# Will this change to a Trainium2 kernel pass its check?

The kernel runs 3 model parts in a row (glmedge, zamba, falcon3) on the 8 cores of one Trainium2 chip. It is written with Tile and Bass and kept as a source tree under src/, which a build step joins into one file. The check builds it, runs it in the instruction-level simulator with the race detector on, and compares the outputs with a reference. The source before the change passes.

## The change

~~~diff
--- a/src/common/arena.py
+++ b/src/common/arena.py
@@ -19,9 +19,21 @@
         return self.tensors[name]
     def __getitem__(self, name):
         return self.tensors[name]
+class Bank:
+    def __init__(self, k, name, handle):
+        self.k, self.name = k, name
+        self.f32, self.bf = handle[:], handle[:].bitcast(BF)
+    def free(self, *marks):
+        self.k.last(self.name, *marks)
 class Ring:
-    def __init__(self, banks):
-        self.banks, self.turn = banks, 0
+    def __init__(self, k, banks):
+        self.k, self.banks, self.turn = k, banks, 0
+    def hold(self, lane):
+        handle = self.banks[self.turn % len(self.banks)]
+        self.turn += 1
+        self.k.now.used[handle.name] = handle[:]
+        lane.wait(*self.k.now.ends.get(handle.name, ()))
+        return Bank(self.k, handle.name, handle)
     def take(self, dtype=F32):
         bank = self.banks[self.turn % len(self.banks)]
         self.turn += 1
--- a/src/common/ctx.py
+++ b/src/common/ctx.py
@@ -1,13 +1,21 @@
 from src.common.arena import Arena, Ring
+from src.common.lanes import Lane
 class Ctx:
     def __init__(self, tc, ins, outs, stack):
         nc = tc.nc
         self.tc, self.nc, self.ins, self.outs, self.stack = tc, nc, ins, outs, stack
-        self.pe, self.act, self.dve, self.pool, self.sp = nc.tensor, nc.scalar, nc.vector, nc.gpsimd, nc.sync
+        engines = (nc.tensor, nc.scalar, nc.vector, nc.gpsimd)
+        self.lanes = [Lane(tc, eng, name) for eng, name in zip(engines, ("pe", "act", "dve", "pool"))]
+        self.pe, self.act, self.dve, self.pool = self.lanes
+        self.sp, self.now = nc.sync, None
         self.arena = Arena(nc, stack)
-        self.mm = Ring(self.arena.banks[0:4])
-        self.tr = Ring(self.arena.banks[4:6])
-        self.sm = Ring(self.arena.banks[6:8])
+        self.mm = Ring(self, self.arena.banks[0:4])
+        self.tr = Ring(self, self.arena.banks[4:6])
+        self.sm = Ring(self, self.arena.banks[6:8])
     def t(self, name):
+        if self.now:
+            self.now.used[name] = self.arena[name][:]
         return self.arena[name]
+    def last(self, name, *marks):
+        self.now.ends[name] = marks
 
--- /dev/null
+++ b/src/common/lanes.py
@@ -0,0 +1,40 @@
+from contextlib import contextmanager
+class Lane:
+    def __init__(self, tc, eng, name):
+        self.eng, self.sem = eng, tc.alloc_semaphore(name)
+        self.start()
+    def __getattr__(self, name):
+        return getattr(self.eng, name)
+    def start(self):
+        self.count, self.seen = 0, {}
+    def tick(self, inst):
+        inst.then_inc(self.sem, 1)
+        self.count += 1
+        return self, self.count
+    def wait(self, *marks):
+        for lane, count in filter(None, marks):
+            if self.seen.get(id(lane), 0) < count:
+                self.eng.wait_ge(lane.sem, count)
+                self.seen[id(lane)] = count
+class Section:
+    def __init__(self):
+        self.used, self.ends, self.marks = {}, {}, {}
+    def post(self, name, *marks):
+        self.marks[name] = marks
+    def get(self, name):
+        return self.marks.get(name, ())
+@contextmanager
+def section(k, name):
+    for lane in k.lanes:
+        lane.start()
+    done, k.now = {}, Section()
+    with k.tc.tile_critical(name=name, done=done):
+        yield k.now
+        full = [(lane, lane.count) for lane in k.lanes if lane.count]
+        for lane, count in full:
+            done[lane.sem, count] = []
+        for tensor, whole in k.now.used.items():
+            for lane, count in k.now.ends.get(tensor, full):
+                done.setdefault((lane.sem, count), []).append(whole)
+    k.now = None
+
--- a/src/common/norms.py
+++ b/src/common/norms.py
@@ -1,10 +1,18 @@
 from src.common.types import ALU, ACTF, F32, X
 def squares(k, out, src):
     junk = k.t("junk" if src.shape[1] <= 512 else "wide")
-    k.act.activation(junk[0 : src.shape[0], 0 : src.shape[1]], src, ACTF.Square, accum_out=out)
-def rstd(k, out, ss, width, eps):
-    k.dve.tensor_scalar(out, ss, 1.0 / width, eps, ALU.mult, ALU.add)
-    k.pool.tensor_tensor(out, out, k.t("mhalf")[0 : out.shape[0], 0 : out.shape[1]], ALU.pow)
+    inst = k.act.activation(junk[0 : src.shape[0], 0 : src.shape[1]], src, ACTF.Square, accum_out=out)
+    return k.act.tick(inst) if k.now else None
+def rstd(k, out, ss, width, eps, *marks):
+    half = k.t("mhalf")[0 : out.shape[0], 0 : out.shape[1]]
+    if not k.now:
+        k.dve.tensor_scalar(out, ss, 1.0 / width, eps, ALU.mult, ALU.add)
+        k.pool.tensor_tensor(out, out, half, ALU.pow)
+        return None
+    k.dve.wait(*marks)
+    mean = k.dve.tick(k.dve.tensor_scalar(out, ss, 1.0 / width, eps, ALU.mult, ALU.add))
+    k.pool.wait(mean)
+    return k.pool.tick(k.pool.tensor_tensor(out, out, half, ALU.pow))
 def gathered(k, out, received):
     k.dve.reduce_sum(out, received.bitcast(F32).rearrange("p r o -> p (r o)"), X)
 
--- a/src/glmedge/attend.py
+++ b/src/glmedge/attend.py
@@ -1,30 +1,54 @@
-from src.common import exchange
-from src.common.types import ACTF, ALU, BF, P, X
+from src.common.types import ACTF, ALU, P, X
 from src.glmedge import config as c
-def attend(k, b):
-    t, qkT, st = k.t, k.t("qkT"), k.t("stat")
-    n = (b + 1) * P
-    prob, probn, probT = t("prob"), t("probn"), t("probT")
+def scores(k, b):
+    t, now, qkT, st = k.t, k.now, k.t("qkT"), k.t("stat")
+    n, prob, probn = (b + 1) * P, k.t("prob"), k.t("probn")
     top, neg, tot, inv = (st[:, o : o + 2] for o in (16, 18, 20, 22))
-    scores = [k.sm.take()[:, 0:n] for _ in range(2)]
-    for h, s in enumerate(scores):
+    banks = [k.sm.hold(k.pe) for _ in range(2)]
+    k.pe.wait(*now.get(f"qkT{b}"))
+    for h, bank in enumerate(banks):
+        s = bank.f32[:, 0:n]
         k.pe.matmul(s, lhsT=qkT[:, h, b, :], rhs=qkT[:, 2, 0 : b + 1, :], start=True, stop=False)
-        k.pe.matmul(s[:, b * P : n], lhsT=t("ident")[:], rhs=t("cbias")[:], start=False, stop=True)
-        k.dve.reduce_max(top[:, h : h + 1], s, X)
-    k.dve.tensor_scalar(neg, top, -c.SCALE, None, ALU.mult)
-    for h, s in enumerate(scores):
-        k.act.activation(prob[:, h, 0:n], s, ACTF.Exp, bias=neg[:, h : h + 1], scale=c.SCALE, accum_out=tot[:, h : h + 1])
-    k.dve.reciprocal(inv, tot)
-    flip = k.tr.take(BF)[:, 0 : 6 * P].rearrange("p (h r t) -> p h r t", h=2, r=3)
+        full = k.pe.tick(k.pe.matmul(s[:, b * P : n], lhsT=t("ident")[:], rhs=t("cbias")[:], start=False, stop=True))
+        k.dve.wait(full, *now.get("softmax over"))
+        high = k.dve.tick(k.dve.reduce_max(top[:, h : h + 1], s, X))
+    k.dve.wait(high)
+    negated = k.dve.tick(k.dve.tensor_scalar(neg, top, -c.SCALE, None, ALU.mult))
+    k.act.wait(negated, *now.get("softmax over"))
+    for h, bank in enumerate(banks):
+        exp = k.act.tick(k.act.activation(prob[:, h, 0:n], bank.f32[:, 0:n], ACTF.Exp, bias=neg[:, h : h + 1], scale=c.SCALE, accum_out=tot[:, h : h + 1]))
+        bank.free(exp)
+    k.dve.wait(exp)
+    over = k.dve.tick(k.dve.reciprocal(inv, tot))
+    k.dve.wait(over, *now.get("probn read"))
     for h in range(2):
-        k.dve.tensor_scalar(probn[:, h, 0:n], prob[:, h, 0:n], inv[:, h : h + 1], None, ALU.mult)
-        for r in range(b + 1):
-            k.pe.transpose(flip[:, h, r, :], probn[:, h, r * P : (r + 1) * P], t("ident")[:])
-    k.act.copy(probT[:, :, 0 : b + 1, :], flip[:, :, 0 : b + 1, :])
-    mix = k.sm.take()[:, 0:256].rearrange("p (h t) -> p h t", h=2)
+        scaled = k.dve.tick(k.dve.tensor_scalar(probn[:, h, 0:n], prob[:, h, 0:n], inv[:, h : h + 1], None, ALU.mult))
+    now.post("softmax over", scaled)
+    now.post("probn", scaled)
+def turn(k, b):
+    bank, probn = k.tr.hold(k.pe), k.t("probn")
+    flip = bank.bf[:, 0 : 6 * P].rearrange("p (h r t) -> p h r t", h=2, r=3)
+    k.pe.wait(*k.now.get("probn"))
     for h in range(2):
         for r in range(b + 1):
-            k.pe.matmul(mix[:, h, :], lhsT=t("v1")[:, r, :], rhs=probT[:, h, r, :], start=r == 0, stop=r == b)
-    k.act.copy(t(f"mixs{b}")[:], mix)
-    exchange.gather(k, t(f"mixg{b}")[:].rearrange("p r h t -> p r (h t)"), t(f"mixs{b}")[:].rearrange("p h t -> p (h t)"))
+            last = k.pe.transpose(flip[:, h, r, :], probn[:, h, r * P : (r + 1) * P], k.t("ident")[:])
+    full = k.pe.tick(last)
+    k.now.post("probn read", full)
+    k.act.wait(full, *k.now.get("probT read"))
+    ready = k.act.tick(k.act.copy(k.t("probT")[:, :, 0 : b + 1, :], flip[:, :, 0 : b + 1, :]))
+    bank.free(ready)
+    k.now.post("probT", ready)
+def mix(k, b):
+    t, bank, probT = k.t, k.mm.hold(k.pe), k.t("probT")
+    mixed = bank.f32[:, 0:256].rearrange("p (h t) -> p h t", h=2)
+    k.pe.wait(*k.now.get("probT"), *k.now.get(f"v1{b}"))
+    for h in range(2):
+        for r in range(b + 1):
+            mm = k.pe.matmul(mixed[:, h, :], lhsT=t("v1")[:, r, :], rhs=probT[:, h, r, :], start=r == 0, stop=r == b)
+    full = k.pe.tick(mm)
+    k.now.post("probT read", full)
+    k.act.wait(full)
+    ready = k.act.tick(k.act.copy(t(f"mixs{b}")[:], mixed))
+    bank.free(ready)
+    k.last(f"mixs{b}", ready)
 
--- a/src/glmedge/enter.py
+++ b/src/glmedge/enter.py
@@ -1,16 +1,22 @@
 from src.common import norms
-from src.common.types import ALU, BF, P
+from src.common.types import ALU, P
 from src.glmedge import config as c
-def enter(k, b):
+def stats(k, b):
     x, stat = k.t(f"in{b}")[:], k.t("stat")
-    norms.squares(k, stat[:, b : b + 1], x)
-    norms.rstd(k, stat[:, 3 + b : 4 + b], stat[:, b : b + 1], c.D, c.EPS)
-    hT = k.t(f"hT{b % 2}")
+    ready = norms.squares(k, stat[:, b : b + 1], x)
+    k.now.post(f"r1{b}", norms.rstd(k, stat[:, 3 + b : 4 + b], stat[:, b : b + 1], c.D, c.EPS, ready))
+def columns(k, b):
+    x, hT = k.t(f"in{b}")[:], k.t(f"hT{b % 2}")
     for h in range(2):
-        bank = k.tr.take(BF)
+        bank = k.tr.hold(k.pe)
         for i in range(8):
             ch = 8 * h + i
-            k.pe.transpose(bank[:, i * P : (i + 1) * P], x[:, ch * P : (ch + 1) * P], k.t("ident")[:])
+            flip = k.pe.transpose(bank.bf[:, i * P : (i + 1) * P], x[:, ch * P : (ch + 1) * P], k.t("ident")[:])
+        full = k.pe.tick(flip)
         g = k.t("gains")[:, 8 * h : 8 * h + 8].unsqueeze(2).broadcast_to([P, 8, P])
-        k.dve.tensor_tensor(hT[:, 8 * h : 8 * h + 8, :], bank.rearrange("p (i t) -> p i t", t=P), g, ALU.mult)
+        k.dve.wait(full, *k.now.get(f"hT{b % 2} read"))
+        ready = k.dve.tick(k.dve.tensor_tensor(hT[:, 8 * h : 8 * h + 8, :], bank.bf.rearrange("p (i t) -> p i t", t=P), g, ALU.mult))
+        bank.free(ready)
+        k.now.post(f"hT{b % 2} half{h}", ready)
+    k.last(f"in{b}", full, *k.now.get(f"r1{b}"))
 
--- a/src/glmedge/plan.py
+++ b/src/glmedge/plan.py
@@ -9,7 +9,7 @@
         a.place(f"wu{i}", m.W_U + i * 12288, [P, c.CHUNKS, 384])
     a.place("wd", m.W_D, [P, c.FCH, c.D])
     for b in range(c.BLOCKS):
-        a.place(f"in{b}", m.A1 + b * 4096, [P, c.D])
+        a.place(f"in{b}", m.W_D + b * 4096, [P, c.D])
         a.place(f"recv{b}", m.A1 + b * 4352, [P, 8, c.SLICE])
         a.place(f"mixg{b}", m.A3 + b * 4096, [P, 8, 2, P])
         a.place(f"x1g{b}", m.A4 + b * 4352, [P, 8, 272])
@@ -45,5 +45,5 @@
     a.place("sin1", s + 2976, [P, 3, 32])
     a.place("cos2", m.A9 + 1024, [P, 3, 64])
     a.place("junk", m.A9, [P, 512])
-    a.place("wide", m.W_U1, [P, c.D])
+    a.place("wide", m.A4 + 8704, [P, c.D])
 
--- a/src/glmedge/qkv.py
+++ b/src/glmedge/qkv.py
@@ -1,29 +1,50 @@
-from src.common.types import ACTF, ALU, BF, P
+from src.common.types import ACTF, ALU, P
 from src.glmedge import config as c
-def qkv(k, b):
+def products(k, b):
     t, hT, w = k.t, k.t(f"hT{b % 2}"), k.t("wqkv")
-    bank = k.mm.take()
+    bank = k.mm.hold(k.pe)
     for ch in range(c.CHUNKS):
-        k.pe.matmul(bank, lhsT=hT[:, ch, :], rhs=w[:, ch, :], start=ch == 0, stop=ch == c.CHUNKS - 1)
+        if ch % 8 == 0:
+            k.pe.wait(*k.now.get(f"hT{b % 2} half{ch // 8}"))
+        mm = k.pe.matmul(bank.f32, lhsT=hT[:, ch, :], rhs=w[:, ch, :], start=ch == 0, stop=ch == c.CHUNKS - 1)
+    full = k.pe.tick(mm)
+    k.now.post(f"hT{b % 2} read", full)
+    k.last("wqkv", full)
     r = t("stat")[:, 3 + b : 4 + b]
-    k.act.activation(t("v1")[:, b, :], bank[:, 384:512], ACTF.Copy, scale=r)
-    heads, qkb = bank[:, 0:384].rearrange("p (h e) -> p h e", h=3), t("qkb")
-    k.act.activation(qkb[:, :, 64:128], heads[:, :, 64:128], ACTF.Copy, scale=r)
-    turn(k, qkb[:, :, 0:64], heads[:, :, 0:64], r, t("cos2")[:, b, :], t("sin1")[:, b, :])
-    flip = k.tr.take(BF)
-    for h in range(3):
-        k.pe.transpose(flip[:, h * P : (h + 1) * P], qkb[:, h, :], t("ident")[:])
-    k.act.copy(t("qkT")[:, :, b, :], flip[:, 0:384].rearrange("p (h t) -> p h t", h=3))
+    k.act.wait(full, *k.now.get(f"r1{b}"), *k.now.get("qkb read"))
+    heads, qkb = bank.f32[:, 0:384].rearrange("p (h e) -> p h e", h=3), t("qkb")
+    plain = k.act.tick(k.act.activation(qkb[:, :, 64:128], heads[:, :, 64:128], ACTF.Copy, scale=r))
+    v = k.act.tick(k.act.activation(t("v1")[:, b, :], bank.f32[:, 384:512], ACTF.Copy, scale=r))
+    k.now.post(f"v1{b}", v)
+    k.dve.wait(full, *k.now.get(f"r1{b}"), *k.now.get("qkb read"))
+    read, turned = turn(k, qkb[:, :, 0:64], heads[:, :, 0:64], r, t("cos2")[:, b, :], t("sin1")[:, b, :])
+    k.now.post("qkb ready", plain, turned)
+    bank.free(v, read)
 def turn(k, out, src, r, cos, sin):
     rot1, rot2 = k.t("rot1")[:], k.t("rot2")[:]
     pairs = lambda a: a.rearrange("p h (i two) -> p h i two", two=2)
     wide = lambda a: a.unsqueeze(1).broadcast_to([P, 3, 32])
     stt = k.dve.scalar_tensor_tensor
+    k.dve.wait(*k.now.get("rot read"))
     stt(rot1, src, r, cos.unsqueeze(1).broadcast_to([P, 3, 64]), ALU.mult, ALU.mult)
     stt(rot2[:, :, :, 0], pairs(src)[:, :, :, 1], r, wide(sin), ALU.mult, ALU.mult)
-    stt(rot2[:, :, :, 1], pairs(src)[:, :, :, 0], r, wide(sin), ALU.mult, ALU.mult)
+    read = k.dve.tick(stt(rot2[:, :, :, 1], pairs(src)[:, :, :, 0], r, wide(sin), ALU.mult, ALU.mult))
+    k.dve.wait(read)
     k.dve.tensor_tensor(pairs(out)[:, :, :, 0], pairs(rot1)[:, :, :, 0], rot2[:, :, :, 0], ALU.subtract)
-    k.dve.tensor_tensor(pairs(out)[:, :, :, 1], pairs(rot1)[:, :, :, 1], rot2[:, :, :, 1], ALU.add)
+    done = k.dve.tick(k.dve.tensor_tensor(pairs(out)[:, :, :, 1], pairs(rot1)[:, :, :, 1], rot2[:, :, :, 1], ALU.add))
+    k.now.post("rot read", done)
+    return read, done
+def columns(k, b):
+    bank, qkb = k.tr.hold(k.pe), k.t("qkb")
+    k.pe.wait(*k.now.get("qkb ready"))
+    for h in range(3):
+        flip = k.pe.transpose(bank.bf[:, h * P : (h + 1) * P], qkb[:, h, :], k.t("ident")[:])
+    full = k.pe.tick(flip)
+    k.now.post("qkb read", full)
+    k.act.wait(full)
+    ready = k.act.tick(k.act.copy(k.t("qkT")[:, :, b, :], bank.bf[:, 0:384].rearrange("p (h t) -> p h t", h=3)))
+    bank.free(ready)
+    k.now.post(f"qkT{b}", ready)
 def double(k):
     for i in range(2):
         k.pool.tensor_copy(k.t("cos2")[:].rearrange("p b (i two) -> p b i two", two=2)[:, :, :, i], k.t("cos1")[:])
--- a/src/schedule.py
+++ b/src/schedule.py
@@ -1,5 +1,6 @@
-from src.common import consts
+from src.common import consts, exchange
 from src.common import plan as m
+from src.common.lanes import section
 from src.common.types import BF
 from src.falcon3 import attend as attend3
 from src.falcon3 import hand, keys
@@ -30,11 +31,18 @@
     for b in range(3):
         k.pool.memset(k.t(f"pay{b}")[:], 0.0)
         k.pool.memset(k.t(f"pay2{b}")[:], 0.0)
+    with section(k, "attention"):
+        for b in range(3):
+            enter.stats(k, b)
+            enter.columns(k, b)
+            qkv.products(k, b)
+            qkv.columns(k, b)
+        for b in range(3):
+            attend.scores(k, b)
+            attend.turn(k, b)
+            attend.mix(k, b)
     for b in range(3):
-        enter.enter(k, b)
-        qkv.qkv(k, b)
-    for b in range(3):
-        attend.attend(k, b)
+        exchange.gather(k, k.t(f"mixg{b}")[:].rearrange("p r h t -> p r (h t)"), k.t(f"mixs{b}")[:].rearrange("p h t -> p (h t)"))
     for b in range(3):
         project.project(k, b)
     for b in range(3):
~~~

## Review

No result has been printed yet; the diff moves attention into one critical section with hand-written semaphore waits and moves the tiles in0 to in2 and wide. This read asks how src/schedule.py orders the loads, the attention steps and the later steps around that section.

~~~text
$ cat -n src/schedule.py | sed -n '1,80p'
1	from src.common import consts
2	from src.common import plan as m
3	from src.common.types import BF
4	from src.falcon3 import attend as attend3
5	from src.falcon3 import hand, keys
6	from src.falcon3 import load as load3
7	from src.falcon3 import out as out3
8	from src.falcon3 import plan as plan3
9	from src.falcon3 import qkv as qkv3
10	from src.falcon3 import setup as setup3
11	from src.glmedge import attend, down, enter, ffn, load, project, qkv
12	from src.glmedge import plan as plan1
13	from src.zamba import gate, inproj, scan, setup, steps, taps
14	from src.zamba import load as load2
15	from src.zamba import plan as plan2
16	def run(k):
17	    nc = k.nc
18	    consts.place(k, m.CONST)
19	    plan1.place(k.arena)
20	    plan2.place(k.arena)
21	    plan3.place(k.arena)
22	    k.y = [[nc.dram_tensor(f"y{layer}_{b}", [128, 8, 256], BF)[:] for b in range(3)] for layer in range(2)]
23	    k.sp_id, k.pool_id = k.sp.partition_id(), k.pool.partition_id()
24	    with nc.allow_non_contiguous_dma(reason="small constants"):
25	        for dst, src in [*load.inputs(k), *load2.constants(k), *load.weights(k)]:
26	            k.sp.dma_start(out=dst, in_=src)
27	    consts.build(k)
28	    consts.columns(k, k.t("gains")[:, 0:26], k.t("graw"), 26)
29	    qkv.double(k)
30	    for b in range(3):
31	        k.pool.memset(k.t(f"pay{b}")[:], 0.0)
32	        k.pool.memset(k.t(f"pay2{b}")[:], 0.0)
33	    for b in range(3):
34	        enter.enter(k, b)
35	        qkv.qkv(k, b)
36	    for b in range(3):
37	        attend.attend(k, b)
38	    for b in range(3):
39	        project.project(k, b)
40	    for b in range(3):
41	        ffn.ffn(k, b)
42	        down.down(k, b)
43	    for b in range(3):
44	        down.leave(k, b)
45	    setup.start(k)
46	    with nc.allow_non_contiguous_dma(reason="narrow columns"):
47	        for dst, src in load2.weights(k):
48	            k.sp.dma_start(out=dst, in_=src)
49	    for b in range(3):
50	        inproj.inproj(k, b)
51	        taps.taps(k, b)
52	        steps.steps(k, b)
53	        gate.gate(k, b, scan.scan(k, b))
54	        gate.out(k, b)
55	    for b in range(3):
56	        gate.leave(k, b)
57	    setup3.start(k)
58	    with nc.allow_non_contiguous_dma(reason="small constants"):
59	        for dst, src in [*load3.constants(k), *load3.weights(k)]:
60	            k.sp.dma_start(out=dst, in_=src)
61	    for piece in range(4):
62	        keys.keys(k, piece)
63	    hand.hand(k)
64	    qkv3.qkv(k)
65	    qkv3.columns(k)
66	    attend3.softmax(k, attend3.scores(k))
67	    attend3.mix(k)
68	    out3.out(k)
~~~

The result showed the loads at lines 24 to 26, constants at 27 to 29, memsets at 30 to 32, then enter, qkv and attend. This read asks which offsets src/glmedge/plan.py gives in0 to in2, wd, wide and their neighbours.

~~~text
$ cat -n src/glmedge/plan.py | sed -n '1,60p'
1	from src.common import plan as m
2	from src.common.types import F32, P
3	from src.glmedge import config as c
4	def place(a):
5	    a.place("wqkv", m.W_QKV, [P, c.CHUNKS, c.QKV])
6	    a.place("wo1", m.W_O1, [P, c.CHUNKS, c.SLICE])
7	    for i in range(2):
8	        a.place(f"wg{i}", m.W_G + i * 12288, [P, c.CHUNKS, 384])
9	        a.place(f"wu{i}", m.W_U + i * 12288, [P, c.CHUNKS, 384])
10	    a.place("wd", m.W_D, [P, c.FCH, c.D])
11	    for b in range(c.BLOCKS):
12	        a.place(f"in{b}", m.A1 + b * 4096, [P, c.D])
13	        a.place(f"recv{b}", m.A1 + b * 4352, [P, 8, c.SLICE])
14	        a.place(f"mixg{b}", m.A3 + b * 4096, [P, 8, 2, P])
15	        a.place(f"x1g{b}", m.A4 + b * 4352, [P, 8, 272])
16	        a.place(f"mixs{b}", m.A8 + b * 512, [P, 2, P])
17	        a.place(f"pay{b}", m.A8 + 1536 + b * 544, [P, 272])
18	    for i in range(2):
19	        a.place(f"hT{i}", m.A2 + i * 4096, [P, c.CHUNKS, P])
20	        a.place(f"part{i}", m.A2 + i * 4352, [P, 8, c.SLICE])
21	        a.place(f"sil{i}", m.A6 + i * 768, [P, 384])
22	        a.place(f"hid{i}", m.A6 + 1536 + i * 1536, [P, c.FF])
23	        a.place(f"hidT{i}", m.A6 + 4608 + i * 1536, [P, c.FCH, P])
24	    o = m.A5
25	    a.place("qkT", o, [P, 3, 3, P])
26	    a.place("v1", o + 2304, [P, 3, P])
27	    a.place("qkb", o + 3072, [P, 3, P])
28	    a.place("rot1", o + 3840, [P, 3, 64], F32)
29	    a.place("rot2", o + 4608, [P, 3, 32, 2], F32)
30	    a.place("prob", o + 5376, [P, 2, 384], F32)
31	    a.place("probn", o + 8448, [P, 2, 384])
32	    a.place("probT", o + 9984, [P, 2, 3, P])
33	    a.place("x_sl", m.A7, [P, 3, c.SLICE])
34	    a.place("res1", m.A7 + 1536, [P, 3, c.SLICE], F32)
35	    a.place("res2", m.A7 + 4608, [P, 3, c.SLICE])
36	    s = m.A8 + 3168
37	    a.place("stat", s, [P, 64], F32)
38	    a.place("xb", s + 256, [P, c.SLICE])
39	    a.place("gains", s + 768, [P, 32], F32)
40	    for b in range(3):
41	        a.place(f"pay2{b}", s + 896 + b * 544, [P, 272])
42	        a.place(f"x2g{b}", m.A3 + b * 4352, [P, 8, 272])
43	    a.place("graw", s + 2528, [32, P])
44	    a.place("cos1", s + 2784, [P, 3, 32])
45	    a.place("sin1", s + 2976, [P, 3, 32])
46	    a.place("cos2", m.A9 + 1024, [P, 3, 64])
47	    a.place("junk", m.A9, [P, 512])
48	    a.place("wide", m.W_U1, [P, c.D])
~~~

The base names in src/glmedge/plan.py come from src/common/plan.py. This grep asks what every base such as W_D, A1, A4 and A9 equals.

~~~text
$ grep -rnE . src/common/plan.py
1:W_QKV, W_O1, W_G, W_U, W_D, W_U1, W_U2 = 0, 16384, 24576, 49152, 73728, 98304, 114688
2:W_Z2, W_O2, W_3, W_O3 = W_QKV, W_G, W_G + 16384, W_U1
3:CACHE_V, CACHE_K, KT_A = W_D, W_O1, W_D + 16384
4:CONST = 119296
5:A1 = CONST + 12288
6:A2 = A1 + 13056
7:A3 = A2 + 8704
8:A4 = A3 + 13056
9:A5 = A4 + 13056
10:A6 = A5 + 11520
11:A7 = A6 + 7680
12:A8 = A7 + 6144
13:A9 = A8 + 6336
14:END = 212_800
~~~

The bases gave W_D = 73728 and W_U1 = 98304. This read asks in which order src/glmedge/load.py loads inputs and weights, wd among them, since the diff puts in0 to in2 at W_D.

~~~text
$ cat -n src/glmedge/load.py | sed -n '1,50p'
1	from concourse import bass
2	from src.common.loads import rows
3	from src.glmedge import config as c
4	def inputs(k):
5	    t, i = k.t, k.ins
6	    for b in range(c.BLOCKS):
7	        yield t(f"in{b}")[:], i["glmedge_x"][b * 128 : (b + 1) * 128, :]
8	    yield t("cos1")[:], rows(i["glmedge_cos"])
9	    yield t("sin1")[:], rows(i["glmedge_sin"])
10	    graw = t("graw")
11	    yield graw[0:16, :], i["glmedge_g_a"].rearrange("(k p) -> k p", p=128)
12	    yield graw[16:18, :], i["glmedge_g_m"].rearrange("(k p) -> k p", p=128)
13	    yield graw[18:20, :], i["zamba_g_a"].rearrange("(k p) -> k p", p=128)
14	    yield graw[20:22, :], i["falcon3_g_a"].rearrange("(k p) -> k p", p=128)
15	    yield graw[22:26, :], i["zamba_g_o"].rearrange("(k p) -> k p", p=128)
16	    yield t("x_sl")[:], rows(i["glmedge_x"][:, bass.ds(k.sp_id * 256, 256)])
17	def weights(k):
18	    t, i = k.t, k.ins
19	    w = t("wqkv")
20	    for h in range(2):
21	        ch = slice(8 * h, 8 * h + 8)
22	        yield w[:, ch, 0:256], rows(i["glmedge_w_q"])[:, ch, :]
23	        yield w[:, ch, 256:384], rows(i["glmedge_w_k"])[:, ch, :]
24	        yield w[:, ch, 384:512], rows(i["glmedge_w_v"])[:, ch, :]
25	    yield t("wo1")[:], rows(i["glmedge_w_o"])
26	    for n in range(2):
27	        cols = slice(384 * n, 384 * n + 384)
28	        yield t(f"wg{n}")[:], rows(i["glmedge_w_gate"])[:, :, cols]
29	        yield t(f"wu{n}")[:], rows(i["glmedge_w_up"])[:, :, cols]
30	    for n in range(2):
31	        cols = slice(1024 * n, 1024 * n + 1024)
32	        yield t("wd")[:, :, cols], rows(i["glmedge_w_down"])[:, :, cols]
~~~

load.py lines 6 to 7 load in0 to in2 and lines 30 to 32 then load wd, so at W_D the later wd load may overwrite the inputs before the section reads them. This read asks how src/common/arena.py makes tiles and what it does on overlap.

~~~text
$ cat -n src/common/arena.py | sed -n '1,60p'
1	from concourse import mybir
2	from src.common.types import BF, F32, P
3	KB = 1024
4	BASE, SIZE = 16512, 212_800
5	class Arena:
6	    def __init__(self, nc, stack):
7	        self.nc, self.tensors, self.spans = nc, {}, {}
8	        left = nc._sbuf_addr_for_side("left")
9	        stack.enter_context(nc.sbuf_tensor("arena", [P, BASE - left + SIZE], mybir.dt.uint8))
10	        self.banks = [nc.alloc_psum_tensor(f"bank{i}", [P, 512], F32) for i in range(8)]
11	    def place(self, name, offset, shape, dtype=BF):
12	        size = 4 if dtype == F32 else 2
13	        for n in shape[1:]:
14	            size *= n
15	        assert offset % 32 == 0 and offset + size <= SIZE, (name, offset, size)
16	        assert name not in self.tensors, name
17	        self.spans[name] = (offset, offset + size)
18	        self.tensors[name] = self.nc.alloc_sbuf_tensor_at(name, list(shape), dtype, offset=BASE + offset)
19	        return self.tensors[name]
20	    def __getitem__(self, name):
21	        return self.tensors[name]
22	class Ring:
23	    def __init__(self, banks):
24	        self.banks, self.turn = banks, 0
25	    def take(self, dtype=F32):
26	        bank = self.banks[self.turn % len(self.banks)]
27	        self.turn += 1
28	        return bank[:] if dtype == F32 else bank[:].bitcast(dtype)
~~~

arena.place asserts alignment, end and a new name, records the span and calls alloc_sbuf_tensor_at, without an overlap test (lines 11 to 19). The placements show wd sized by c.FCH and c.D and the inputs by c.D. This grep asks what values src/glmedge/config.py gives them.

~~~text
$ grep -rnE = src/glmedge/config.py
1:D, TOKENS, BLOCKS = 2048, 384, 3
2:CHUNKS = D // 128
3:SLICE = D // 8
4:HEADS, HD, ROT = 2, 128, 64
5:QKV = HEADS * HD + 2 * HD
6:FF = 6144 // 8
7:FCH = FF // 128
8:EPS = 1e-6
9:SCALE = 0.088388348
~~~

FCH is 6 and D is 2048, so wd spans 73728 to 73728 + 6 x 2048 x 2 = 98304 and covers in0 to in2. This grep asks where overlapping raw SBUF tensors are handled.

~~~text
$ grep -rnE 'alloc_sbuf_tensor_at|another tensor|overwritten by|stale (read|bytes|tensor)|read of (bytes|memory)|now belongs|last written (by|through)' lib/concourse
(library or docs, not printed)
~~~

The Tile library pages may also tell how overlapping placed tensors behave. This grep asks where docs speak of placed tensors that overlap and of reads the simulator refuses.

~~~text
$ grep -rnE 'sbuf_tensor_at|overlap|uninitiali[sz]ed|unwritten|another tensor|stale' docs
(library or docs, not printed)
~~~

The greps pointed to lib/concourse/bass_interp_rust.pyi lines 461 to 462 for raising on bytes last written through another tensor, and to docs/trainium-docs/programming-models/02-tile.md line 154 for aliases at section edges. This read asks which entry and exit orders the page gives a section with done.

~~~text
$ cat -n docs/trainium-docs/programming-models/02-tile.md | sed -n '130,172p'
(library or docs, not printed)
~~~

For a section with done, the page (02-tile.md lines 153 to 154) says that Tile holds a body's instruction until prior work on the tensors which that instruction uses is done, and that tensors placed by alloc_sbuf_tensor_at on common bytes under different names are aliases: in ordinary code, and between such code and a body, Tile orders their accesses as if they overlapped in one tensor. The earlier grep pointed to lib/concourse/bass_interp_rust.pyi lines 461 to 462. This read asks what the simulator does with a read of bytes that another tensor wrote last.

~~~text
$ cat -n lib/concourse/bass_interp_rust.pyi | sed -n '450,480p'
(library or docs, not printed)
~~~

By the simulator stub, a read of bytes another tensor wrote last raises while the read check is on, and its lines 461 to 462 give that check a default of on. The changed wide tile lies at A4 + 8704. This read asks which other tiles src/zamba/plan.py places there and where its constants lie, since the constants load before the section.

~~~text
$ cat -n src/zamba/plan.py | sed -n '1,38p'
1	from src.common import plan as m
2	from src.common.types import F32, P
3	from src.zamba import config as c
4	def place(a):
5	    a.place("wv2", m.W_U1, [P, c.CHUNKS, c.VAL])
6	    a.place("ws2", m.W_U2, [P, c.CHUNKS, 136])
7	    a.place("wz2", m.W_Z2, [P, c.CHUNKS, c.VAL])
8	    a.place("wo2", m.W_O2, [P, c.OCH, c.D])
9	    o = m.CONST + 3328
10	    a.place("taps", o, [P, c.TAPS, c.WIDE])
11	    a.place("rows", o + 5120, [P, 3, 8])
12	    a.place("dtb", o + 5184, [P, 8], F32)
13	    a.place("decay", o + 5216, [P, 8], F32)
14	    a.place("skip", o + 5248, [P, 8], F32)
15	    a.place("m", o + 5376, [P, c.VAL], F32)
16	    a.place("mb", o + 7424, [P, c.VAL])
17	    a.place("link", o + 8448, [P, P])
18	    for i in range(2):
19	        a.place(f"tapped{i}", m.A4 + i * 5120, [P, c.TAPS, c.WIDE])
20	        a.place(f"fade{i}", m.A5 + i * 2048, [P, 8, P])
21	        a.place(f"mask{i}", m.A5 + 4096 + i * 2048, [P, 8, P])
22	        a.place(f"u{i}", m.A6 + i * 1280, [P, c.WIDE])
23	        a.place(f"sz{i}", m.A6 + 3584 + i * 1024, [P, c.VAL])
24	        a.place(f"part2{i}", m.A2 + i * 4352, [P, 8, 272])
25	    for b in range(c.BLOCKS):
26	        a.place(f"recv2{b}", m.A1 + b * 4352, [P, 8, 272])
27	    a.place("pgT", m.A4 + 10240, [64, 2, 3, P])
28	    a.place("runT", m.A4 + 11776, [72, 3, P])
29	    a.place("vdt", m.A5 + 8192, [P, 3, 8, 64])
30	    a.place("val", m.A6 + 2560, [P, c.VAL])
31	    a.place("vskip", m.A6 + 5632, [P, c.VAL], F32)
32	    a.place("mT", m.A7, [P, c.OCH, P])
33	    a.place("step", m.A7 + 1024, [P, 16, 8], F32)
34	    a.place("res3", m.A7 + 1536, [P, 3, 256])
35	    a.place("dsp", m.A9 + 1024, [P, 3, 24])
36	    a.place("rsp", m.A9 + 1184, [P, 72])
37	    a.place("pg", m.A7 + 3072, [P, P])
~~~

src/zamba/plan.py places tapped1, pgT and runT on bytes of wide, and its base o is CONST + 3328. This read asks whether any early load of constants in src/zamba/load.py writes within 73728 to 98304 or over the new place of wide.

~~~text
$ cat -n src/zamba/load.py | sed -n '1,20p'
1	from concourse import bass
2	from src.common.loads import rows
3	from src.zamba import config as c
4	def constants(k):
5	    t, i, pid = k.t, k.ins, k.sp_id
6	    taps, rw = t("taps"), t("rows")
7	    for first, base, offset, n in ((0, 0, pid * 512, 512), (512, 4096, pid // 2 * 64, 64), (576, 4352, pid // 2 * 64, 64)):
8	        yield taps[:, :, first : first + n], i["zamba_taps"][:, bass.ds(offset + base, n)].partition_broadcast(128)
9	    for j, name in enumerate(("dt_bias", "a_log", "skip")):
10	        yield rw[:, j, :], i[f"zamba_{name}"][:].partition_broadcast(128)
11	def weights(k):
12	    t, i, pid = k.t, k.ins, k.sp_id
13	    u = i["zamba_w_u"]
14	    yield t("wv2")[:], rows(u[:, bass.ds(pid * 512, 512)])
15	    yield t("ws2")[:, :, 0:64], rows(u[:, bass.ds(pid // 2 * 64 + 4096, 64)])
16	    yield t("ws2")[:, :, 64:128], rows(u[:, bass.ds(pid // 2 * 64 + 4352, 64)])
17	    yield t("ws2")[:, :, 128:136], rows(i["zamba_w_dt"])
18	    yield t("wz2")[:], rows(i["zamba_w_z"])
19	    yield t("wo2")[:], rows(i["zamba_w_o"])
~~~

The early constants of src/zamba/load.py lie from CONST + 3328 on, elsewhere; the simulator stub showed the read check defaulting to on. The question left is what the check of the changed kernel prints.

## Verdict

1. The change moves in0 to in2 from A1 to W_D + b * 4096, moves wide to A4 + 8704, and puts attention into a tile_critical section with done and hand-written waits.
2. src/glmedge/plan.py line 10 places wd at W_D = 73728. Its size is 6 x 2048 x 2 = 24576 bytes, so it ends at 98304. The three inputs take 3 x 4096 = 12288 bytes and end at 86016, wholly inside wd.
3. src/schedule.py lines 24 to 26 issue the inputs (load.py line 7) and then the weights, wd included (load.py lines 30 to 32), before the section. The diff leaves that order alone.
4. Before, the inputs at A1 lay outside wd. Now Tile's alias rule likely orders the input load, then the wd load, then the section's reads. Each wait is kept, but in the wrong order for the data: stats and columns read in0 after wd has replaced it. The simulator stub says such a read raises by default.
5. wide spans A4 + 8704 to A4 + 12800, inside A4's 13056 bytes. It shares bytes with x1g2, tapped1, pgT and runT; the early constants of src/zamba/load.py lie from CONST + 3328 on, elsewhere.
6. In the diff, hold waits for the marks that free left on a PSUM bank, and the waits for earlier readers of qkb, rot2, probn and probT use posted marks; no cycle was found there.
7. By line 163 of 02-tile.md, the compile stops when done= lists memory other than a tile whose bytes also belong to a pool or to a tensor that is not an alias of it, and arena.py line 9 opens a tensor called arena over the whole range. This weighs less than step 4.

Forecast: bad read.

## The check

~~~text
tile_stack_glmedge_zamba_falcon3.py: 40 modules, 1044 lines
E   concourse.bass_interp.WorkerFailure: Worker process crashed during simulation: 1 (exit code 1), 2 (exit code 1), 3 (exit code 1), 4 (exit code 1), 5 (exit code 1), 6 (exit code 1), 7 (exit code 1), 8 (exit code 1)
E   Worker 1 raised RuntimeError: Attempt to read data for sbuf tensor timed_kernel/in0_116 (id: 29) accessed memory that's potentially conflicting with
E     - timed_kernel/wd_115 (debug: Some(OpDebugInfo(OpDebugInfoData { op_name: None, tensorizer_id: None, filename: Some("tile_stack_glmedge_zamba_falcon3.py"), lineno: Some(30), bass_funcname: Some("common_arena__Arena.place"), kernel_name: Some("test_tile_stack_glmedge_zamba_falcon3:timed_kernel"), 
E    [len(self.mem_ids) = 155]
E   caused by RuntimeError: in instruction I-320: OpDebugInfo(OpDebugInfoData { op_name: None, tensorizer_id: None, filename: Some("tile_stack_glmedge_zamba_falcon3.py"), lineno: Some(243), bass_funcname: Some("common_norms__squares"), kernel_name: Some("test_tile_stack_glmedge_zamba_falcon3:timed_kernel"), 
E   (The other workers' errors are in this exception's `raised`, and on stderr.)
1 failed
~~~

## Finding the cause

The run answered the question: in0 was read in norms.squares while wd held its bytes, as lines 10 and 12 of src/glmedge/plan.py imply. With wide moved away, W_U1 may be free for the inputs. This grep asks which tiles lie at W_U1 or W_U2 across src.

~~~text
$ grep -rnE 'W_U1|W_U2|W_O3|W_D|KT_A|CACHE_V|m\.A4' src
src/common/plan.py:1:W_QKV, W_O1, W_G, W_U, W_D, W_U1, W_U2 = 0, 16384, 24576, 49152, 73728, 98304, 114688
src/common/plan.py:2:W_Z2, W_O2, W_3, W_O3 = W_QKV, W_G, W_G + 16384, W_U1
src/common/plan.py:3:CACHE_V, CACHE_K, KT_A = W_D, W_O1, W_D + 16384
src/zamba/plan.py:5:    a.place("wv2", m.W_U1, [P, c.CHUNKS, c.VAL])
src/zamba/plan.py:6:    a.place("ws2", m.W_U2, [P, c.CHUNKS, 136])
src/zamba/plan.py:19:        a.place(f"tapped{i}", m.A4 + i * 5120, [P, c.TAPS, c.WIDE])
src/zamba/plan.py:27:    a.place("pgT", m.A4 + 10240, [64, 2, 3, P])
src/zamba/plan.py:28:    a.place("runT", m.A4 + 11776, [72, 3, P])
src/glmedge/plan.py:10:    a.place("wd", m.W_D, [P, c.FCH, c.D])
src/glmedge/plan.py:12:        a.place(f"in{b}", m.W_D + b * 4096, [P, c.D])
src/glmedge/plan.py:15:        a.place(f"x1g{b}", m.A4 + b * 4352, [P, 8, 272])
src/glmedge/plan.py:48:    a.place("wide", m.A4 + 8704, [P, c.D])
src/falcon3/plan.py:6:    a.place("wo3", m.W_O3, [P, 4, c.D])
src/falcon3/plan.py:7:    a.place("vc", m.CACHE_V, [P, c.MINE, 2, c.HD])
src/falcon3/plan.py:10:        a.place(f"kT{i}", (m.KT_A, m.A3)[i], [P, 8, 2, c.PAST])
src/falcon3/plan.py:11:    a.place("qbd", m.W_U2, [P, 2, c.STEP * c.MINE])
src/falcon3/plan.py:12:    a.place("pbd", m.W_U2 + 2176, [P, 2, c.STEP * c.MINE])
~~~

The grep gave wv2 and wo3 at W_U1 (W_O3 = W_U1) and ws2, qbd and pbd from W_U2 on; wo3, qbd and pbd come from src/falcon3/plan.py. This read asks what it puts between 98304 and 114688.

~~~text
$ cat -n src/falcon3/plan.py | sed -n '1,50p'
1	from src.common import plan as m
2	from src.common.types import F32, P
3	from src.falcon3 import config as c
4	def place(a):
5	    a.place("w3", m.W_3, [P, c.CHUNKS, 1024])
6	    a.place("wo3", m.W_O3, [P, 4, c.D])
7	    a.place("vc", m.CACHE_V, [P, c.MINE, 2, c.HD])
8	    for i in range(2):
9	        a.place(f"kc{i}", m.CACHE_K + i * 4096, [P, 4, 2, c.HD])
10	        a.place(f"kT{i}", (m.KT_A, m.A3)[i], [P, 8, 2, c.PAST])
11	    a.place("qbd", m.W_U2, [P, 2, c.STEP * c.MINE])
12	    a.place("pbd", m.W_U2 + 2176, [P, 2, c.STEP * c.MINE])
13	    o = m.W_Z2
14	    a.place("y3g", o, [P, c.D])
15	    a.place("y1r", o + 4096, [P, 8, 256])
16	    a.place("y3s", o + 8192, [c.MINE, c.D])
17	    for i in range(2):
18	        a.place(f"turn{i}", o + 12288 + i * 2048, [c.SEQ, 4, P], F32)
19	    a.place("y3o", o + 12288, [c.SEQ, c.D])
20	    o = m.A3 + 8192
21	    a.place("h3g", o, [P, 8, 80])
22	    a.place("qr", o + 1280, [c.SEQ, c.G, 2, P])
23	    a.place("kr", o + 2304, [c.SEQ, 2, P])
24	    a.place("vr", o + 2816, [c.SEQ, c.HD])
25	    a.place("p3", o + 3328, [c.ROWS, 272], F32)
26	    o = m.A8
27	    a.place("qall", o, [P, 2, c.ROWS])
28	    a.place("kTn", o + 128, [P, 2, c.MINE])
29	    a.place("pT", o + 192, [P, 2, c.ROWS])
30	    a.place("pTn", o + 320, [c.MINE, c.ROWS])
31	    a.place("mixT", o + 384, [P, 2, c.ROWS])
32	    a.place("pay3", o + 512, [P, 80])
33	    a.place("pick", o + 672, [P, c.SEQ])
34	    a.place("half", o + 736, [c.SEQ, c.MINE])
35	    a.place("own", o + 768, [c.ROWS, c.MINE])
36	    a.place("fold", o + 800, [P, c.SEQ])
37	    a.place("cos3", o + 864, [c.SEQ, P])
38	    a.place("sin3", o + 1120, [c.SEQ, P])
39	    a.place("p3n", o + 1536, [c.ROWS, 272])
40	    a.place("mix3", o + 2080, [c.ROWS, c.HD])
41	    a.place("vn", o + 2592, [c.MINE, c.HD])
~~~

src/falcon3/plan.py places wo3 at W_U1 and qbd and pbd from W_U2 on. This grep asks what the Falcon loads write.

~~~text
$ grep -rnE 'yield|def ' src/falcon3/load.py
3:def constants(k):
5:        yield k.t(f"{name}3")[:], k.ins[f"falcon3_{name}"][0, :].partition_broadcast(c.SEQ)
6:def keys(k, piece):
9:def weights(k):
13:        yield t("w3")[:, :, first : first + wide], rows(i[f"falcon3_w_{name}"])
14:    yield t("vc")[:], i["falcon3_v_past"][:, 0].rearrange("b (p j) e -> p b j e", j=2)
15:    yield t("wo3")[:], rows(i["falcon3_w_o"])
~~~

The results gave wv2 and wo3 at W_U1, with ws2, qbd and pbd only from W_U2 = 114688 on; load.py of zamba and falcon3 load wv2 and wo3, after attention in src/schedule.py. The question is whether in0 to in2 at W_U1 keep their bytes until the section reads them.

The message names a read of in0 in norms.squares whose bytes wd wrote last. The changed line 12 of src/glmedge/plan.py put the inputs at W_D, 73728 to 86016, inside wd, 73728 to 98304 (line 10). src/schedule.py lines 25 to 26 of the old print load the inputs first and wd afterwards, both ahead of the section, so wd replaces all three inputs before stats and columns read them. Waits inside the section cannot cure that order. W_U1 = 98304 was left by wide, which the change moved to A4 + 8704. The inputs there end at 98304 + 12288 = 110592, below W_U2 = 114688; its other tenants wv2 and wo3 are loaded only after attention. The patch keeps the inputs off A1.

~~~diff
--- a/src/glmedge/plan.py
+++ b/src/glmedge/plan.py
@@ -9,7 +9,7 @@
         a.place(f"wu{i}", m.W_U + i * 12288, [P, c.CHUNKS, 384])
     a.place("wd", m.W_D, [P, c.FCH, c.D])
     for b in range(c.BLOCKS):
-        a.place(f"in{b}", m.W_D + b * 4096, [P, c.D])
+        a.place(f"in{b}", m.W_U1 + b * 4096, [P, c.D])
         a.place(f"recv{b}", m.A1 + b * 4352, [P, 8, c.SLICE])
         a.place(f"mixg{b}", m.A3 + b * 4096, [P, 8, 2, P])
         a.place(f"x1g{b}", m.A4 + b * 4352, [P, 8, 272])
~~~

The read of in0 should no longer meet bytes of wd, and the kernel likely passes the check, with the section and its done values unchanged. A remaining risk is a missing wait inside the section, which the race detector would likely name.

~~~text
tile_stack_glmedge_zamba_falcon3.py: 40 modules, 1044 lines
E   concourse.bass_interp.WorkerRaceCondition: Worker process crashed during simulation: 1 (exit code 1), 2 (exit code 1), 3 (exit code 1), 4 (exit code 1), 5 (exit code 1), 6 (exit code 1), 7 (exit code 1), 8 (exit code 1)
E   Worker 1 raised bass_rust.PsumBankConflict: PSUM bank conflict (core 0): DVE READ(bank0) and the earlier Activation READ(bank0) both use PSUM bank 0, partitions 0-31, and nothing orders them: the earlier instruction is Activation instruction #3 and engine DVE is only synchronized with Activation instructions through #2. Two engines may not access one 2048-byte PSUM bank within the same 32-partition quadrant at the same time, reads included and whether or not their bytes overlap (here partitions 0-127 on Activation and 0-127 on DVE): the bank is one single-ported RAM per partition and the hardware does not arbitrate. On trn2 the NEFF runs to completion and NRT reports TRAINIUM_NC_ERROR_TYPE_PSUM_COLLISION (NRT_EXEC_COMPLETED_WITH_ERR, code 1004), a colliding read can return corrupted data and a colliding Activation or DVE write is mostly dropped; measured for every pairing of a PE write, an Activation read or write and a DVE read or write in one block, clean across quadrants and across banks. Order the two with a semaphore wait, or put them on different banks. (neuron-cc's schedul
E   Prior Instruction I-365 : ACT Activation wait:S[pool]>=1 out=[dt.bfloat16@timed_kernel/qkb_146_set+64:[[384, 128], [128, 3], [1, 64]]] in=[dt.float32@bank0_set+64:[[512, 128], [128, 3], [1, 64]], 0, dt.float32@timed_kernel/stat_155_set+3:[[64, 128], [1, 1]], 0] func=ActivationFunctionType.Copy  update:S[act]++1 layer=timed_kernel
E   Current Instruction I-369 : DVE TensorScalarPtr wait:S[Pool_88]>=26 out=[dt.float32@timed_kernel/rot1_147_set:[[192, 128], [1, 192]]] in=[dt.float32@bank0_set:[[512, 128], [128, 3], [1, 64]], dt.float32@timed_kernel/stat_155_set+3:[[64, 128], [1, 1]], dt.bfloat16@timed_kernel/cos2_167_set:[[192, 128], [0, 3], [1, 64]]] op0=AluOpType.mult reverse0=False op1=AluOpType.mult reverse1=False apply_transpose=False is_tensor_scalar_addr=False is_scalar_tensor_tensor=True is_tensor_tensor_scan=False negate_second_output=False  layer=timed_kernel
E   Prior READ AP: PhysicalAccessPattern(ap=[[512, 128], [128, 3], [1, 64]], offset=64, dtype=dt.float32, dynamic_ap_info=None, memref='bank0', memsetref='bank0_set', shape_register=None, bass_ap=None)
E   Current READ AP: PhysicalAccessPattern(ap=[[512, 128], [128, 3], [1, 64]], offset=0, dtype=dt.float32, dynamic_ap_info=None, memref='bank0', memsetref='bank0_set', shape_register=None, bass_ap=None)
E   Prior Instruction Traceback:
E     File "test_sim_stack_glmedge_zamba_falcon3.py", line 1161, in test_tile_stack_glmedge_zamba_falcon3
E       _rtest()
E     File "test_sim_stack_glmedge_zamba_falcon3.py", line 867, in test_tile_stack_glmedge_zamba_falcon3
E       _ret = tile_stack_glmedge_zamba_falcon3_kernel(tc, ins, outs)
E     File "src/main.py:34, in tile_stack_glmedge_zamba_falcon3_kernel
E       schedule__run(common_ctx__Ctx(tc, ins, outs, stack))
E     File "src/schedule.py:38, in schedule__run
E       glmedge_qkv__products(k, b)
E     File "src/glmedge/qkv.py:16, in glmedge_qkv__products
E       plain = k.act.tick(k.act.activation(qkb[:, :, 64:128], heads[:, :, 64:128], common_types__ACTF.Copy, scale=r))
E   Current Instruction Traceback:
E     File "test_sim_stack_glmedge_zamba_falcon3.py", line 1161, in test_tile_stack_glmedge_zamba_falcon3
E       _rtest()
E     File "test_sim_stack_glmedge_zamba_falcon3.py", line 867, in test_tile_stack_glmedge_zamba_falcon3
E       _ret = tile_stack_glmedge_zamba_falcon3_kernel(tc, ins, outs)
E     File "src/main.py:34, in tile_stack_glmedge_zamba_falcon3_kernel
E       schedule__run(common_ctx__Ctx(tc, ins, outs, stack))
E     File "src/schedule.py:38, in schedule__run
E       glmedge_qkv__products(k, b)
E     File "src/glmedge/qkv.py:20, in glmedge_qkv__products
E       read, turned = glmedge_qkv__turn(k, qkb[:, :, 0:64], heads[:, :, 0:64], r, t("cos2")[:, b, :], t("sin1")[:, b, :])
E     File "src/glmedge/qkv.py:29, in glmedge_qkv__turn
E       stt(rot1, src, r, cos.unsqueeze(1).broadcast_to([common_types__P, 3, 64]), common_types__ALU.mult, common_types__ALU.mult)
E   (The other workers' errors are in this exception's `raised`, and on stderr.)
1 failed
~~~

The inputs at W_U1 answered the last question: in0 was read and the run went on to I-369. It stopped on PSUM bank 0, where ACT and DVE both read in qkv.products and turn without order. This patch asks whether a DVE wait on the mark v, the second ACT read, settles that bank.

PsumBankConflict names two reads of bank0 that nothing orders: the ACT activation I-365, src/glmedge/qkv.py line 16, and the DVE scalar_tensor_tensor I-369, line 29, called from line 20. By the message, two engines may not access one PSUM bank within the same 32-partition quadrant at once, even for reads of different columns. In products the changed code makes ACT wait for full, r1 and the qkb mark, and makes DVE wait for the same marks; so nothing orders their reads of the bank. ACT reads it twice, for plain and then for v, with v ticked last. The change moved both reads into the section and gave neither a wait on the other. The patch makes DVE wait for v, hence for both ACT reads; bank.free(v, read) still guards the next use.

~~~diff
--- a/src/glmedge/qkv.py
+++ b/src/glmedge/qkv.py
@@ -16,7 +16,7 @@
     plain = k.act.tick(k.act.activation(qkb[:, :, 64:128], heads[:, :, 64:128], ACTF.Copy, scale=r))
     v = k.act.tick(k.act.activation(t("v1")[:, b, :], bank.f32[:, 384:512], ACTF.Copy, scale=r))
     k.now.post(f"v1{b}", v)
-    k.dve.wait(full, *k.now.get(f"r1{b}"), *k.now.get("qkb read"))
+    k.dve.wait(full, v, *k.now.get(f"r1{b}"), *k.now.get("qkb read"))
     read, turned = turn(k, qkb[:, :, 0:64], heads[:, :, 0:64], r, t("cos2")[:, b, :], t("sin1")[:, b, :])
     k.now.post("qkb ready", plain, turned)
     bank.free(v, read)
~~~

DVE likely starts its three reads of the qkv bank after ACT has finished both of its reads, so the conflict on bank 0 should be gone for every block, and the kernel likely passes the check.

~~~text
tile_stack_glmedge_zamba_falcon3.py: 40 modules, 1044 lines
Relative error of output 0 in the simulator: 4.263e-03
Relative error of output 1 in the simulator: 6.463e-03
Relative error of output 2 in the simulator: 7.228e-03
1 passed
~~~

The fix was run again with one part left out at a time (lines of the changed kernel):
- src/glmedge/plan.py:12: needed; without it: E   concourse.bass_interp.WorkerFailure: Worker process crashed during simulation: 1 (exit code 1), 2 (exit code 1), 3 (exit code 1), 4 (exit code 1), 5 (exit code 1), 6 (exit code 1), 7 (exit code 1)
- src/glmedge/qkv.py:19: needed; without it: E   concourse.bass_interp.WorkerRaceCondition: Worker process crashed during simulation: 2 (exit code 1), 3 (exit code 1), 4 (exit code 1), 5 (exit code 1), 6 (exit code 1), 7 (exit code 1), 8 (exit c

## Why

The change placed in0 to in2 at W_D in src/glmedge/plan.py, inside wd. src/schedule.py issues the input loads, then the wd load, then attention, so norms.squares read in0 from bytes that wd wrote last; the first run names both tiles. With the inputs at W_U1, the next run got past that read and stopped on PSUM bank 0: in src/glmedge/qkv.py nothing ordered DVE's read in turn after ACT's read in products. Adding v to the DVE wait let the kernel pass; leaving out either edit failed again.

The verdict named the bad read. The first try slipped in forecasting a likely pass with the section unchanged: ACT and DVE there read one bank unordered.

In these runs, the inputs failed inside wd, whose later load overwrote them before their reads, and held at W_U1, outside wd.

Read before the verdict: src/schedule.py:1-80, src/glmedge/plan.py:1-60, src/glmedge/load.py:1-50, src/common/arena.py:1-60, docs/trainium-docs/programming-models/02-tile.md:130-172, lib/concourse/bass_interp_rust.pyi:450-480, src/zamba/plan.py:1-38, src/zamba/load.py:1-20.
